# Will this change to a Trainium2 kernel pass its check?

The kernel runs 3 model parts in a row (internlm, longf, tinymoe) on the 8 cores of one Trainium2 chip. It is written with Tile and Bass and kept as a source tree under src/, which a build step joins into one file. The check builds it, runs it in the instruction-level simulator with the race detector on, and compares the outputs with a reference. The source before the change passes.

## The change

~~~diff
--- a/src/longf/plan.py
+++ b/src/longf/plan.py
@@ -43,6 +43,7 @@
         self.norms = s.take("norms", [P, len(NORMS), WIDTH], BF16, "attn2-ffn2")
         s = k.area(GATHERED, GATHERED + 12_288)
         self.near_parts = [s.take("near_parts", [NEAR, CORES, width], BF16, "attn2-crit2") for width in NEAR_PARTS]
+        self.xT_last = k.arena.sbuf("x2T_last", [P, STEPS, P], BF16, GATHERED + 10_240, "ffn2")
         s = k.area(Y_ALL, Y_ALL + 4096)
         self.near_sum = s.take("near_sum", [NEAR, WIDTH], F32, "crit2")
         s = k.area(WORK_END - 1760, WORK_END)
--- a/src/longf/tokens.py
+++ b/src/longf/tokens.py
@@ -1,13 +1,13 @@
 from src.common.evac import copy
 from src.common.pe import cut, flip
 from src.common.types import BF16, P
-from src.longf.config import FIRST_TILE, SOURCE_CORES, STEPS
+from src.longf.config import FIRST_TILE, SOURCE_CORES, STEPS, TILES
 def rows_of(before, j):
     return before.y_all[FIRST_TILE + j][:, 0:SOURCE_CORES, :].rearrange("t r c -> t (r c)")
 def keep_rows(k, plan, before, j):
     k.nc.sync.dma_start(out=plan.x_rows[j * P : (j + 1) * P, :], in_=rows_of(before, j))
 def flip_tokens(k, plan, before, j):
-    plan.flipped[j] = plan.xT.take()
+    plan.flipped[j] = plan.xT_last if j == TILES - 1 else plan.xT.take()
     bank = k.flips.take("flip", [P, STEPS, P], BF16)
     flip(k.nc, bank, cut(rows_of(before, j)), k.consts.ident)
     copy(k.nc, "dve", plan.flipped[j][:], bank[:])
--- a/src/score.py
+++ b/src/score.py
@@ -3,8 +3,8 @@
 q J10 J11 K0 J12 F2 S0 J13 R3
 J20 T0 J21 K1 V0 J22 F3 S1 J23 R4 C
 J30 T1 J31 K2 V1 J32 F4 S2 J33
-J40 T2 J41 K3 V2 J42 S3 J43 y3 O1 T3
-K4 V3 O2 O0 S4 O3
+J40 T2 J41 K3 V2 J42 S3 J43 y3 T3
+K4 V3 O1 O2 O0 S4 O3
 """
 CROSSING = """
 X0 P0 H0 X1 P1 H1 Q0 N y2
@@ -12,11 +12,12 @@
 LONGF = """
 X2 x1 U1@1 U2@1 U3@1 P2 H2 a0 n0 T4 a1 a2 V4 g0 g1
 n1 x2 E1@2 g2 g3 y2
-n2 n3 n4 n5 O4 B M w0 t0 v0 w1 X3 P3 H3 t1 v1
-n6 Q1 w2 x3 U4@3 U0@3 Y0@3 E2@3 w3 t2 v2 y4 t3 v3 W o0
+n2 n3 n4 n5 n6 O4 B M w0 Q1 y8
 """
 TINYMOE = """
-m0 m1 L0 m2 A0 Y1 Y2 L1 o1 D0 A1 E3 Y3 L2 o2 D1 A2 E4 Y4 D2
-u0 u1 u2 d0 d1 d2 d3 d4 d5 o3 L3 A3 D3 L4 A4 D4 Z0 o4 Z1 Z2
+m0 x3 U4@3 U0@3 Y0@3 E2@3 m1 L0 m2 A0
+t0 v0 w1 X3 P3 H3 t1 v1 w2 t2 v2 w3 Y1 t3 v3 Y2 W o0
+L1 D0 A1 E3 Y3 L2 o1 D1 A2 E4 Y4 D2 o2
+L3 A3 u0 u1 u2 D3 d0 d1 d2 d3 d4 d5 o3 L4 A4 D4 Z0 o4 Z1 Z2
 """
 
--- a/src/tinymoe/plan.py
+++ b/src/tinymoe/plan.py
@@ -35,7 +35,7 @@
         s = k.area(Y_ALL - 256, Y_ALL)
         self.gain = s.take("gain3", [P, STEPS // 2, 2], BF16, "attn2-moe2")
         self.gates = s.take("gates", [TOKENS, EXPERTS], BF16, "attn2-moe2")
-        s = k.area(GATHERED, GATHERED + 12_288)
+        s = k.area(GATHERED, GATHERED + 10_240)
         self.parts = s.take("parts3", [TOKENS, CORES, COLUMNS], F32, "ffn2-out")
         self.y_all = s.take("y3_all", [TOKENS, CORES, COLUMNS], BF16, "ffn2-out")
         self.total = s.take("total3", [TOKENS, COLUMNS], BF16, "ffn2-out")
~~~

## Review

The diff moves the last flipped token tile of longf out of xT into a fixed buffer x2T_last at GATHERED + 10_240, and shortens the tinymoe area to end there. This look follows the first hunk: where do xT, near_parts and the other tiles of src/longf/plan.py lie, and with which life spans?

~~~text
$ cat -n src/longf/plan.py | sed -n '1,70p'
1	from src.common.arena import D, Ring
2	from src.common.memory import BIASES, EARLY, GATHERED, LATE, WEIGHTS2, WORK, WORK_END, X_OWN, Y_ALL
3	from src.common.types import BF16, CORES, F32, P
4	from src.longf.config import HALF, HEADS, HIDDEN_STEPS, NEAR, NEAR_PARTS, NEAR_TILES, NORMS, OWN, QKV, ROWS, STEPS, TILES, TOKENS, WIDTH
5	class Plan:
6	    def __init__(self, k):
7	        a = k.arena
8	        s = k.area(WEIGHTS2, X_OWN)
9	        self.w_qkv = s.take("w2_qkv", [P, STEPS, QKV], BF16, "load-attn2")
10	        self.w_o = s.take("w2_o", [P, STEPS, WIDTH], BF16, "load-ffn2")
11	        self.w_up = s.take("w2_up", [P, STEPS, HIDDEN_STEPS * P], BF16, "load-ffn2")
12	        self.w_down = s.take("w2_down", [P, HIDDEN_STEPS, WIDTH], BF16, "load-ffn2")
13	        s = k.area(BIASES, WORK)
14	        self.rows = s.take("rows", [ROWS, WIDTH], BF16, "load-ffn2")
15	        self.b_up = s.take("b_up", [HIDDEN_STEPS, P], BF16, "load-ffn2")
16	        self._attention(k)
17	        self._near(k)
18	        self._own(k)
19	    def _attention(self, k):
20	        s = k.area(EARLY, LATE)
21	        self.weights = s.ring("weights2", [P, 3, P], BF16, 4, "attn2-crit2")
22	        self.weightsT = s.ring("weights2T", [P, 3, P], BF16, 4, "attn2-crit2")
23	        self.small = s.ring("small2", [P, 4, HEADS], F32, 4, "attn2-crit2")
24	        self.qkv = s.take("qkv2", [P, TILES, QKV], BF16, "attn2-crit2")
25	        self.qkT = s.take("qk2T", [P, 2, TOKENS], BF16, "attn2-crit2")
26	        s = k.area(WORK, WORK_END - 1760)
27	        self.mix = s.take("mix2", [P, TOKENS], BF16, "attn2-ffn2")
28	        self.mix_all = s.take("mix2_all", [P, CORES, OWN], BF16, "attn2-ffn2")
29	        self.near_wide = s.take("near_wide", [NEAR, WIDTH], BF16, "crit2")
30	        self.weighted, self.flipped = {}, {}
31	    def _near(self, k):
32	        s = k.area(LATE, LATE + 12_288)
33	        self.xT = s.ring("x2T", [P, STEPS, P], BF16, 2, "attn2")
34	        self.near_mix = s.take("near_mix", [P, NEAR], BF16, "attn2-crit2")
35	        self.near_mix_all = s.take("near_mix_all", [P, CORES, NEAR], BF16, "attn2-crit2")
36	        self.near_mask = s.take("near_mask", [NEAR, NEAR_TILES * P], BF16, "attn2-crit2")
37	        self.picks = [s.take("pick", [P, NEAR], BF16, "attn2-crit2") for _ in range(2)]
38	        self.near_hidden = s.take("near_hidden", [P, HIDDEN_STEPS, NEAR], BF16, "crit2")
39	        self.near_mid = s.take("near_mid", [NEAR, WIDTH], BF16, "crit2")
40	        self.near_midT = s.take("near_midT", [P, STEPS, NEAR], BF16, "crit2")
41	        self.near_part = [s.take("near_part", [NEAR, width], BF16, "crit2") for width in NEAR_PARTS]
42	        s = k.area(D + 1536, GATHERED)
43	        self.norms = s.take("norms", [P, len(NORMS), WIDTH], BF16, "attn2-ffn2")
44	        s = k.area(GATHERED, GATHERED + 12_288)
45	        self.near_parts = [s.take("near_parts", [NEAR, CORES, width], BF16, "attn2-crit2") for width in NEAR_PARTS]
46	        s = k.area(Y_ALL, Y_ALL + 4096)
47	        self.near_sum = s.take("near_sum", [NEAR, WIDTH], F32, "crit2")
48	        s = k.area(WORK_END - 1760, WORK_END)
49	        self.near_y = s.take("near_y", [NEAR, WIDTH], BF16, "crit2-out")
50	        self.scratch = s.ring("scratch2", [P, 24], F32, 2, "crit2-ffn2")
51	    def _own(self, k):
52	        s = k.area(Y_ALL + 12_288, BIASES)
53	        self.part = s.take("part2", [P, CORES, STEPS, OWN], BF16, "ffn2")
54	        self.mid = s.take("mid2", [P, HALF], BF16, "ffn2")
55	        self.midT = s.take("mid2T", [P, STEPS, OWN], BF16, "ffn2")
56	        s = k.area(X_OWN, Y_ALL)
57	        self.sum = s.take("sum2", [P, HALF], F32, "ffn2")
58	        self.total = s.take("total2", [P, STEPS, OWN], BF16, "ffn2")
59	        s = k.area(WEIGHTS2, WEIGHTS2 + 4608)
60	        self.hidden = s.take("hidden2", [P, HIDDEN_STEPS, TOKENS], BF16, "ffn2-out")
61	        self.wide = s.take("wide2", [P, HALF], BF16, "ffn2-out")
62	        self.y = s.take("y2", [P, HALF], BF16, "ffn2-out")
63	        s = k.area(GATHERED + 12_288, GATHERED + 20_480)
64	        self.midT_all = s.take("mid2T_all", [P, CORES, STEPS, OWN], BF16, "attn2-ffn2")
65	        self.x_own = s.take("x2_own", [P, HALF], BF16, "attn2-ffn2")
66	        self.biases = s.take("biases", [P, HIDDEN_STEPS + STEPS], BF16, "attn2-ffn2")
67	        self.eighth = s.take("b_down_eighth", [P, STEPS], F32, "attn2-ffn2")
68	        s = k.area(D + 28_672, D + 36_864)
69	        self.parts = s.take("parts2", [P, CORES, STEPS * OWN], BF16, "attn2-ffn2")
70	        self.x_rows = k.nc.dram_tensor("x2_rows", [TOKENS, WIDTH], BF16)
~~~

Plan lines 31-45 put the ring x2T at LATE with two slots and phase attn2, and near_parts at GATHERED with phase attn2-crit2, while the diff gives x2T_last phase ffn2 beside it. The names GATHERED, LATE and X_OWN come from src/common/memory.py by line 2. Which offsets do they hold?

~~~text
$ cat -n src/common/memory.py | sed -n '1,60p'
1	from src.common.arena import C, D, END
2	from src.common.program import CONSTANTS_END
3	WEIGHTS2 = CONSTANTS_END
4	X_OWN = WEIGHTS2 + 23_040
5	Y_ALL = X_OWN + 2560
6	BIASES = Y_ALL + 5 * 4096
7	WORK = BIASES + 1792
8	WORK_END = END
9	EARLY = C
10	LATE = C + 12_288
11	GATHERED = D + 8192
~~~

Plan lines 33 and 45 name the neighbours of the new tile, yet not how a phase label is used, nor which other tiles sit at GATHERED. This look takes the name GATHERED and the call k.arena.sbuf from the first hunk: which lines of src/ place a tile there, and where are sbuf, area and the phase list defined?

~~~text
$ grep -rnE 'GATHERED|def sbuf|def area|def take|def ring|attn2"|PHASES|^STEPS|^TILES|^NEAR|^TOKENS|^COLUMNS|^EXPERTS' src
src/tinymoe/config.py:1:TOKENS = 96
src/tinymoe/config.py:4:EXPERTS = 5
src/tinymoe/config.py:6:STEPS = WIDTH // 128
src/tinymoe/config.py:8:COLUMNS = WIDTH // 8
src/tinymoe/plan.py:2:from src.common.memory import GATHERED, WORK, WORK_END, Y_ALL
src/tinymoe/plan.py:38:        s = k.area(GATHERED, GATHERED + 12_288)
src/internlm/config.py:1:TOKENS = 640
src/internlm/config.py:3:TILES = TOKENS // 128
src/internlm/config.py:8:STEPS = WIDTH // 128
src/internlm/config.py:13:COLUMNS = 256
src/internlm/plan.py:2:from src.common.memory import BIASES, GATHERED, WORK, WORK_END, X_OWN, Y_ALL
src/internlm/plan.py:18:        self.mix_all = [a.sbuf("mix_all", [P, CORES, QUERIES, P], BF16, GATHERED + 4096 * i, "load-proj1") for i in tiles]
src/internlm/plan.py:20:        self.y = Ring(a, "y", [P, COLUMNS], BF16, D, 3, "proj1-attn2")
src/internlm/plan.py:22:        self.y_all = [a.sbuf("y_all", [P, CORES, COLUMNS], BF16, Y_ALL + 4096 * ORDER.index(i), "load-attn2") for i in tiles]
src/common/arena.py:8:PHASES = ("load", "attn1", "proj1", "attn2", "crit2", "ffn2", "moe", "moe2", "out")
src/common/arena.py:21:        first, last = (PHASES.index(x) for x in (life.split("-") * 2)[:2])
src/common/arena.py:30:    def sbuf(self, name, shape, dtype, at, life):
src/common/arena.py:45:    def take(self, name, shape, dtype, life):
src/common/arena.py:47:    def ring(self, name, shape, dtype, count, life):
src/common/arena.py:52:    def take(self, name, shape, dtype):
src/common/arena.py:61:    def take(self):
src/common/memory.py:11:GATHERED = D + 8192
src/common/program.py:25:    def area(self, start=CONSTANTS_END, end=END):
src/longf/config.py:1:TOKENS = 512
src/longf/config.py:3:TILES = TOKENS // 128
src/longf/config.py:7:STEPS = WIDTH // 128
src/longf/config.py:18:NEAR = 96
src/longf/config.py:19:NEAR_TILES = 3
src/longf/config.py:20:NEAR_PARTS = (512, 256)
src/longf/near.py:8:COLUMNS = (slice(0, NEAR_PARTS[0]), slice(NEAR_PARTS[0], WIDTH))
src/longf/plan.py:2:from src.common.memory import BIASES, EARLY, GATHERED, LATE, WEIGHTS2, WORK, WORK_END, X_OWN, Y_ALL
src/longf/plan.py:9:        self.w_qkv = s.take("w2_qkv", [P, STEPS, QKV], BF16, "load-attn2")
src/longf/plan.py:33:        self.xT = s.ring("x2T", [P, STEPS, P], BF16, 2, "attn2")
src/longf/plan.py:42:        s = k.area(D + 1536, GATHERED)
src/longf/plan.py:44:        s = k.area(GATHERED, GATHERED + 12_288)
src/longf/plan.py:63:        s = k.area(GATHERED + 12_288, GATHERED + 20_480)
~~~

GATHERED is D + 8192 and LATE is C + 12_288; arena.py lines 8-47 hold the phase list, where ffn2 comes after attn2 and crit2. Three tile groups start at GATHERED: longf, tinymoe and internlm mix_all. How does arena.py refuse overlaps, and what are C, D and END?

~~~text
$ cat -n src/common/arena.py | sed -n '1,75p'
1	from math import prod
2	from src.common.types import BYTES
3	SLOT = 36_864
4	A, B, C, D = (n * SLOT for n in range(4))
5	SMALL = 4 * SLOT
6	END = 212_800
7	BANK = 2048
8	PHASES = ("load", "attn1", "proj1", "attn2", "crit2", "ffn2", "moe", "moe2", "out")
9	def size_of(shape, dtype):
10	    return -(-prod(shape[1:]) * BYTES[dtype] // 32) * 32
11	class Arena:
12	    def __init__(self, tc, stack):
13	        self.pool = stack.enter_context(tc.sbuf_pool(name="arena", bufs=1))
14	        self.banks = stack.enter_context(tc.psum_pool(name="banks", bufs=1))
15	        self.spots = []
16	        self.count = 0
17	    def fresh(self, name):
18	        self.count += 1
19	        return f"{name}_{self.count}"
20	    def claim(self, name, at, size, life):
21	        first, last = (PHASES.index(x) for x in (life.split("-") * 2)[:2])
22	        assert at % 32 == 0 and at + size <= END, (name, at, size)
23	        for other, lo, hi, since, until in self.spots:
24	            clash = at < hi and lo < at + size and first <= until and since <= last
25	            assert not clash, f"{name} and {other} share bytes"
26	        self.spots.append((name, at, at + size, first, last))
27	    def put(self, name, shape, dtype, at):
28	        label = self.fresh(name)
29	        return self.pool.tile(list(shape), dtype, name=label, tag=label, offset=at)
30	    def sbuf(self, name, shape, dtype, at, life):
31	        self.claim(name, at, size_of(shape, dtype), life)
32	        return self.put(name, shape, dtype, at)
33	    def psum(self, name, shape, dtype, bank):
34	        assert bank + -(-prod(shape[1:]) * BYTES[dtype] // BANK) <= 8, name
35	        label = self.fresh(name)
36	        return self.banks.tile(list(shape), dtype, name=label, tag=label, offset=bank * BANK)
37	class Area:
38	    def __init__(self, arena, start, end):
39	        self.arena, self.at, self.end = arena, start, end
40	    def _room(self, name, shape, dtype, count=1):
41	        at = self.at
42	        self.at += size_of(shape, dtype) * count
43	        assert self.at <= self.end, f"{name} ends at {self.at}, past {self.end}"
44	        return at
45	    def take(self, name, shape, dtype, life):
46	        return self.arena.sbuf(name, shape, dtype, self._room(name, shape, dtype), life)
47	    def ring(self, name, shape, dtype, count, life):
48	        return Ring(self.arena, name, shape, dtype, self._room(name, shape, dtype, count), count, life)
49	class Banks:
50	    def __init__(self, arena, banks, width=1):
51	        self.arena, self.places, self.turn = arena, banks[::width], 0
52	    def take(self, name, shape, dtype):
53	        bank = self.places[self.turn % len(self.places)]
54	        self.turn += 1
55	        return self.arena.psum(name, shape, dtype, bank)
56	class Ring:
57	    def __init__(self, arena, name, shape, dtype, at, count, life):
58	        self.arena, self.name, self.shape, self.dtype, self.at, self.count, self.turn = arena, name, list(shape), dtype, at, count, 0
59	        self.size = size_of(shape, dtype)
60	        arena.claim(name, at, self.size * count, life)
61	    def take(self):
62	        at = self.at + self.size * (self.turn % self.count)
63	        self.turn += 1
64	        return self.arena.put(self.name, self.shape, self.dtype, at)
~~~

Arena lines 17-36 show that claim refuses two tiles whose byte ranges and declared phase spans both overlap, and that put gives each tile its own tag and a fixed offset, so bytes may be shared when the phase spans do not overlap. Hazards named: x2T_last over near_parts, x2T_last over the tinymoe group, a third x2T ring slot reuse, and the score order. Which lines write and read flipped, near_parts and parts3?

~~~text
$ grep -rnE 'flipped|near_parts|xT\b|rows_of|keep_rows|flip_tokens|x_rows|parts3|plan\.parts|^WIDTH|^P =|^CORES|FIRST_TILE =|near_mask|plan\.picks|near_sum' src
src/tinymoe/tokens.py:6:def flip_tokens(k, plan, rows):
src/tinymoe/config.py:2:WIDTH = 1536
src/tinymoe/output.py:13:    link.scatter(plan.parts[:], plan.part[:], "R t (S c) -> S t R c")
src/tinymoe/output.py:16:        k.nc.vector.tensor_reduce(plan.total[:], plan.parts[:].rearrange("t r c -> t c r"), FREE, ALU.add)
src/tinymoe/plan.py:39:        self.parts = s.take("parts3", [TOKENS, CORES, COLUMNS], F32, "ffn2-out")
src/schedule.py:53:            "F": lambda i: tokens1.flip_tokens(k, p, i),
src/schedule.py:65:        def flip_tokens(j):
src/schedule.py:66:            tokens2.keep_rows(k, p, self.one, j)
src/schedule.py:67:            tokens2.flip_tokens(k, p, self.one, j)
src/schedule.py:70:            self.connect([t[:] for t in (p.near_mix_all, *p.near_parts, *last)], 5, "near")
src/schedule.py:103:            "X": flip_tokens,
src/schedule.py:134:            lambda: tokens3.flip_tokens(k, p, rows),
src/internlm/tokens.py:19:def flip_tokens(k, plan, i):
src/internlm/tokens.py:20:    xT = plan.flipped[i] = plan.xT.take()
src/internlm/tokens.py:25:        copy(k.nc, engine, xT[:, half * HALF : (half + 1) * HALF, :], bank[:])
src/internlm/config.py:2:WIDTH = 2048
src/internlm/plan.py:17:        self.xT = Ring(a, "xT", [P, STEPS, P], BF16, D, 2, "attn1")
src/internlm/plan.py:39:        self.flipped, self.projected, self.heads, self.weighted = {}, {}, {}, {}
src/internlm/qkv.py:8:    out, xT, size = plan.projected[i], plan.flipped[i], STEPS // CHUNKS
src/internlm/qkv.py:15:            k.nc.tensor.matmul(out[:, at : at + width], lhsT=xT[:, s, :], rhs=rhs, start=start, stop=stop, skip_group_check=True)
src/common/types.py:8:P = 128
src/common/types.py:9:CORES = 8
src/longf/tokens.py:5:def rows_of(before, j):
src/longf/tokens.py:7:def keep_rows(k, plan, before, j):
src/longf/tokens.py:8:    k.nc.sync.dma_start(out=plan.x_rows[j * P : (j + 1) * P, :], in_=rows_of(before, j))
src/longf/tokens.py:9:def flip_tokens(k, plan, before, j):
src/longf/tokens.py:10:    plan.flipped[j] = plan.xT.take()
src/longf/tokens.py:12:    flip(k.nc, bank, cut(rows_of(before, j)), k.consts.ident)
src/longf/tokens.py:13:    copy(k.nc, "dve", plan.flipped[j][:], bank[:])
src/longf/config.py:2:WIDTH = 768
src/longf/config.py:16:FIRST_TILE = 1
src/longf/near.py:7:from src.longf.tokens import rows_of
src/longf/near.py:12:    for n, pick in enumerate(plan.picks):
src/longf/near.py:15:    nc.gpsimd.memset(plan.near_mask[:], 0.0)
src/longf/near.py:16:    keep(nc, plan.near_mask[:], 1, ALU.is_ge, WINDOW - 1, -2, MASKED)
src/longf/near.py:17:    keep(nc, plan.near_mask[:], -1, ALU.is_ge, WINDOW + 1, 2, MASKED)
src/longf/near.py:24:    wide_chain(k, out, [bias, *((pick[:], rows_of(before, n)) for n, pick in enumerate(plan.picks))], True, False)
src/longf/near.py:54:    for columns, part, parts, engine in zip(COLUMNS, plan.near_part, plan.near_parts, ("act", "dve")):
src/longf/near.py:59:    for columns, parts, engine in zip(COLUMNS, plan.near_parts, (k.nc.vector, k.nc.gpsimd)):
src/longf/near.py:60:        add_parts(engine, plan.near_sum[:, columns], parts[:])
(52 lines in all)
~~~

The grep, cut at 40 of 52 lines, shows near.py using near_parts at lines 54 and 59 and summing its tiles at line 60, schedule.py 65-70 calling flip_tokens and handing near_parts to connect, and output.py 13-16 for parts3; longf readers of flipped were not all shown. Which letter runs which step, and in what order are the links made?

~~~text
$ cat -n src/schedule.py | sed -n '1,80p'
1	import re
2	from contextlib import ExitStack
3	from src import score
4	from src.common.exchange import exchange
5	from src.common.pe import keep_warm
6	from src.common.program import Program
7	from src.common.types import F32, P
8	from src.internlm import attention as attention1
9	from src.internlm import loads as loads1
10	from src.internlm import output as output1
11	from src.internlm import qkv as qkv1
12	from src.internlm import tokens as tokens1
13	from src.internlm.config import STEPS as STEPS1
14	from src.internlm.config import TILES as TILES1
15	from src.internlm.plan import Plan as Plan1
16	from src.longf import attention as attention2
17	from src.longf import loads as loads2
18	from src.longf import near, own
19	from src.longf import qkv as qkv2
20	from src.longf import tokens as tokens2
21	from src.longf.plan import Plan as Plan2
22	from src.tinymoe import experts as experts3
23	from src.tinymoe import loads as loads3
24	from src.tinymoe import output as output3
25	from src.tinymoe import tokens as tokens3
26	from src.tinymoe.plan import Plan as Plan3
27	QUARTER = STEPS1 // 4
28	class Schedule:
29	    def __init__(self, k):
30	        self.k, self.core, self.pool_core = k, k.nc.sync.partition_id(), k.nc.gpsimd.partition_id()
31	        self.one, self.two, self.three = Plan1(k), Plan2(k), Plan3(k)
32	        self.links = ExitStack()
33	        self.link = self.mark = None
34	        self.steps = self.internlm() | self.longf() | self.tinymoe()
35	    def connect(self, outs, sends, stream=None):
36	        self.links.close()
37	        self.link = self.links.enter_context(exchange(self.k.tc, outs, sends, stream))
38	    def play(self, words):
39	        for word in words.split():
40	            name, numbers, mark = re.fullmatch(r"([A-Za-z])(\d*)(?:@(\d+))?", word).groups()
41	            self.mark = mark and int(mark)
42	            self.steps[name](*map(int, numbers))
43	    def load(self, loads):
44	        self.k.stream.load(loads, self.mark)
45	    def begin(self):
46	        self.load(loads1.first_loads(self.k, self.one))
47	        self.connect([t[:] for t in self.one.mix_all[:-1] + self.one.y_all[:-1]], 2 * (TILES1 - 1))
48	    def internlm(self):
49	        k, p = self.k, self.one
50	        return {
51	            "I": lambda: self.load(loads1.output_loads(k, p)),
52	            "R": lambda i: tokens1.statistics(k, p, i, self.pool_core),
53	            "F": lambda i: tokens1.flip_tokens(k, p, i),
54	            "G": lambda c: tokens1.fold_gain(k, p, c),
55	            "J": lambda i, q: qkv1.project(k, p, i, range(q * QUARTER, (q + 1) * QUARTER)),
56	            "K": lambda i: qkv1.flip_heads(k, p, i),
57	            "S": lambda i: attention1.weigh(k, p, i),
58	            "T": lambda i: attention1.flip_weights(k, p, i),
59	            "V": lambda i: attention1.mix_values(k, self.link, p, i),
60	            "O": lambda i: output1.project_out(k, self.link, p, i),
61	            "U": lambda i: output1.store_output(k, p, i),
62	        }
63	    def longf(self):
64	        k, p = self.k, self.two
65	        def flip_tokens(j):
66	            tokens2.keep_rows(k, p, self.one, j)
67	            tokens2.flip_tokens(k, p, self.one, j)
68	        def near_links():
69	            last = (self.one.mix_all[-1], self.one.y_all[-1])
70	            self.connect([t[:] for t in (p.near_mix_all, *p.near_parts, *last)], 5, "near")
71	        def last_links():
72	            arrivals = (p.mix_all, p.midT_all, p.parts, self.three.parts, self.three.y_all)
73	            self.connect([t[:] for t in arrivals] + [p.y_rows[:, :]], 6, "last")
74	        group = attention2.near_group()
75	        tile = attention2.tile_group
76	        near_steps = (
77	            lambda: near.begin_projection(k, p, self.one),
78	            lambda: near.end_projection(k, p),
79	            lambda: near.flip_mid(k, p),
80	            lambda: near.lift(k, p),
~~~

Lines 1-80 of schedule.py hold the internlm and the first longf steps, and the diff moves letters of the LONGF and TINYMOE lists such as X3, P3, H3 and Q1. This look follows flip_tokens at lines 103 and 134: what do the remaining letters run, and what do the marks after the at sign mean?

~~~text
$ cat -n src/schedule.py | sed -n '81,160p'
81	            lambda: near.begin_lower(k, p),
82	            lambda: near.lower(k, self.link, p),
83	            lambda: near.finish(k, p),
84	        )
85	        near_attention = (
86	            lambda: attention2.weigh(k, p, group),
87	            lambda: attention2.flip_weights(k, p, group),
88	            lambda: (attention2.mix_values(k, p, group, p.near_mix[:]), attention2.gather_near(self.link, p)),
89	        )
90	        own_steps = (
91	            lambda: attention2.scatter_own(self.link, p),
92	            lambda: own.project(k, p),
93	            lambda: own.gather_mid(k, self.link, p),
94	            lambda: own.scatter_parts(self.link, p),
95	            lambda: (own.finish(k, self.link, p), own.store_output(k, p)),
96	        )
97	        return {
98	            "x": lambda n: k.marks.mark(n),
99	            "C": lambda: k.consts.late(),
100	            "y": lambda n: keep_warm(k.nc, k.flips.take("warm", [P, 512], F32)[:], p.w_o[:, 0, 0:512], 2 * n),
101	            "N": lambda: near.constants(k, p),
102	            "g": lambda n: near.spread_norm(k, p, n),
103	            "X": flip_tokens,
104	            "P": lambda j: qkv2.project(k, p, j),
105	            "H": lambda j: qkv2.flip_heads(k, p, j),
106	            "Q": lambda n: (near_links, last_links)[n](),
107	            "q": lambda: self.load(loads2.head_loads(k, p, self.pool_core)),
108	            "b": lambda: self.load(loads2.bias_loads(k, p, self.core)),
109	            "r": lambda: self.load(loads2.row_loads(k, p)),
110	            "B": lambda: self.load(loads2.step_bias_loads(k, p)),
111	            "W": lambda: self.load(loads2.own_loads(k, p, self.core)),
112	            "w": lambda j: attention2.weigh(k, p, tile(j)),
113	            "t": lambda j: attention2.flip_weights(k, p, tile(j)),
114	            "v": lambda j: attention2.mix_values(k, p, tile(j), p.mix[:, j * 128 : (j + 1) * 128]),
115	            "a": lambda n: near_attention[n](),
116	            "n": lambda n: near_steps[n](),
117	            "o": lambda n: own_steps[n](),
118	            "u": lambda f: own.lift(k, p, f),
119	            "d": lambda s: own.lower(k, p, s),
120	        }
121	    def tinymoe(self):
122	        k, p = self.k, self.three
123	        rows = self.two.near_y[:]
124	        sums, hidden = {}, {}
125	        def lift(x):
126	            sums[x] = experts3.lift(k, p, x)
127	        def gate(x):
128	            hidden[x] = experts3.gate(k, p, x, sums[x])
129	        def lower(x):
130	            if x == 0:
131	                self.sums = experts3.output_banks(k)
132	            experts3.lower(k, p, x, hidden[x], self.sums)
133	        token_steps = (
134	            lambda: tokens3.flip_tokens(k, p, rows),
135	            lambda: tokens3.scales(k, p, rows),
136	            lambda: tokens3.factors(k, p),
137	        )
138	        last_steps = (
139	            lambda: (output3.partial(k, p, self.sums, rows), output3.scatter(self.link, p)),
140	            lambda: output3.gather(k, self.link, p),
141	            lambda: output3.store(k, p),
142	        )
143	        return {
144	            "M": lambda: self.load(loads3.small_loads(k, p)),
145	            "E": lambda x: self.load(loads3.lift_loads(k, p, x)),
146	            "Y": lambda x: self.load(loads3.lower_loads(k, p, x)),
147	            "m": lambda n: token_steps[n](),
148	            "L": lift,
149	            "A": gate,
150	            "D": lower,
151	            "Z": lambda n: last_steps[n](),
152	        }
153	def run(tc, ins, outs, stack):
154	    with tc.manual_schedule():
155	        s = Schedule(Program(tc, ins, outs, stack))
156	        s.begin()
157	        for words in (score.INTERNLM, score.CROSSING, score.LONGF, score.TINYMOE):
158	            s.play(words)
159	        s.links.close()
~~~

Lines 97-151 map X to flip_tokens, n6 to near.finish and Q1 to last_links with two.parts, three.parts and three.y_all; the at sign sets self.mark, which self.load passes to stream.load. In the new score X3, P3, H3, t, v and W follow Q1, n6, m0, E2, L0 and A0. Where does tinymoe/plan.py place its expert weights and working tiles, and with which phases?

~~~text
$ cat -n src/tinymoe/plan.py | sed -n '1,50p'
1	from src.common.arena import A, B, C, D
2	from src.common.memory import GATHERED, WORK, WORK_END, Y_ALL
3	from src.common.types import BF16, CORES, F32, P
4	from src.tinymoe.config import COLUMNS, EXPERTS, HIDDEN, HIDDEN_STEPS, SOURCE_WIDTH, STEPS, TOKENS, WIDTH
5	MATRIX = 12_288
6	PLACES = (
7	    (A, "attn1-moe", A + 2 * MATRIX, "attn1-moe"),
8	    (B, "load-moe", B + 2 * MATRIX, "load-moe"),
9	    (C + MATRIX, "ffn2-moe", C, "moe"),
10	    (A, "moe2", A + 2 * MATRIX, "moe2"),
11	    (B, "moe2", B + 2 * MATRIX, "moe2"),
12	)
13	class Plan:
14	    def __init__(self, k):
15	        a = k.arena
16	        self.gate, self.up, self.down = [], [], []
17	        for lift, lift_life, lower, lower_life in PLACES:
18	            self.gate.append(a.sbuf("gate", [P, STEPS, HIDDEN], BF16, lift, lift_life))
19	            self.up.append(a.sbuf("up", [P, STEPS, HIDDEN], BF16, lift + MATRIX, lift_life))
20	            self.down.append(a.sbuf("down", [P, HIDDEN_STEPS, WIDTH], BF16, lower, lower_life))
21	        s = k.area(Y_ALL, Y_ALL + 12_288)
22	        self.hT = s.take("hT", [P, STEPS, TOKENS], BF16, "moe-moe2")
23	        self.root = s.take("root3", [P, TOKENS], F32, "moe-moe2")
24	        self.factor = s.take("factor", [P, EXPERTS, TOKENS], F32, "moe-moe2")
25	        self.gated = s.ring("gated", [P, HIDDEN_STEPS, TOKENS], F32, 2, "moe-moe2")
26	        self.lifted = s.ring("lifted", [P, HIDDEN_STEPS, TOKENS], F32, 2, "moe-moe2")
27	        self.hidden = s.ring("hidden3", [P, HIDDEN_STEPS, TOKENS], BF16, 2, "moe-moe2")
28	        s = k.area(WORK + 13_824, WORK_END - 1760)
29	        self.mean_square = s.take("mean_square3", [TOKENS, 1], F32, "moe")
30	        self.scale = s.take("scale3", [TOKENS, 1], F32, "moe")
31	        self.high = s.take("high", [TOKENS, 1], BF16, "moe")
32	        self.low = s.take("low", [TOKENS, 1], F32, "moe")
33	        self.scales = s.take("scales", [TOKENS, 2, TOKENS], BF16, "moe")
34	        self.junk = a.sbuf("junk3", [TOKENS, SOURCE_WIDTH], BF16, D, "moe")
35	        s = k.area(Y_ALL - 256, Y_ALL)
36	        self.gain = s.take("gain3", [P, STEPS // 2, 2], BF16, "attn2-moe2")
37	        self.gates = s.take("gates", [TOKENS, EXPERTS], BF16, "attn2-moe2")
38	        s = k.area(GATHERED, GATHERED + 12_288)
39	        self.parts = s.take("parts3", [TOKENS, CORES, COLUMNS], F32, "ffn2-out")
40	        self.y_all = s.take("y3_all", [TOKENS, CORES, COLUMNS], BF16, "ffn2-out")
41	        self.total = s.take("total3", [TOKENS, COLUMNS], BF16, "ffn2-out")
42	        self.part = a.sbuf("part3", [TOKENS, WIDTH], F32, C, "moe2-out")
~~~

Lines 5-42 of tinymoe/plan.py put gate 2 at C + 12_288, the bytes of the x2T ring, and hT at Y_ALL, on bytes that near_sum and an early y_all tile also use. Two further hazards: X3 now follows E2 and m0, and X3 reads y_all[4], an arrival of the near link, after Q1 closes that link. What does the exchange wait for at entry and close?

~~~text
$ cat -n src/common/exchange.py | sed -n '1,80p'
1	from contextlib import contextmanager
2	from src.common.types import CHIP
3	class Exchange:
4	    def __init__(self, handle):
5	        self.handle, self.used = handle, 0
6	    def _send(self, out, src, **pattern):
7	        sem = self.handle.sems[self.used]
8	        self.used += 1
9	        got = self.handle.remote_dma_broadcast_einops(out, src, remote_sem=sem, **pattern)
10	        self.handle.wait_inc(sem, got, acquire=[out])
11	    def gather(self, out, src, pattern, **sizes):
12	        self._send(out, src, repeat=pattern, sizes=sizes)
13	    def scatter(self, out, src, pattern, **sizes):
14	        self._send(out, src, rearrange=pattern, sizes=sizes)
15	@contextmanager
16	def exchange(tc, outs, sends, stream=None):
17	    with tc.collective(replica_groups=CHIP, shared_outs=outs, sems=sends, stream=stream) as handle:
18	        yield Exchange(handle)
~~~

Exchange lines 6-18 give each send its own semaphore and call wait_inc with the destination as acquire, inside tc.collective, so those lines do not tell what closing does. The open question is whether a tile received before the close is still safely read by X3 afterwards. Where does lib/ define collective, its close and wait_inc?

~~~text
$ grep -rnE 'def collective|def wait_inc|shared_outs|class .*Collective|acquire: ' lib/concourse
(library or docs, not printed)
~~~

The grep pointed to lib/concourse/tile.py 603-1076 for the collective class, with no body printed, so closing stays open. The placement of hT, root and factor at Y_ALL bears on m0, m2, L0 and A0 now preceding X3, and D0 now precedes o1. What index does ORDER give y_all[4], and which PSUM banks does each step take?

~~~text
$ grep -rnE 'ORDER|Banks\(|\.psum\(|output_banks|\.(flips|wide|sums|spare|banks|work|own|scores|lifts|outs)\b.*take\(' src
src/tinymoe/tokens.py:7:    bank = k.flips.take("flip", [P, SOURCE_STEPS, TOKENS], BF16)
src/tinymoe/tokens.py:22:    root = k.sums.take("root", [P, TOKENS], F32)
src/tinymoe/tokens.py:25:    factor = k.sums.take("factor", [P, EXPERTS, TOKENS], F32)
src/tinymoe/experts.py:7:        bank = k.lifts.take("lift", [P, HIDDEN_STEPS, TOKENS], F32)
src/tinymoe/experts.py:27:def output_banks(k):
src/tinymoe/experts.py:28:    return [k.arena.psum("down3", [TOKENS, BANK_COLUMNS], F32, bank) for bank in (1, 6, 7)][: WIDTH // BANK_COLUMNS]
src/schedule.py:100:            "y": lambda n: keep_warm(k.nc, k.flips.take("warm", [P, 512], F32)[:], p.w_o[:, 0, 0:512], 2 * n),
src/schedule.py:131:                self.sums = experts3.output_banks(k)
src/internlm/tokens.py:23:        bank = k.flips.take("flip", [P, HALF, P], BF16)
src/internlm/plan.py:5:ORDER = (1, 2, 3, 4, 0)
src/internlm/plan.py:22:        self.y_all = [a.sbuf("y_all", [P, CORES, COLUMNS], BF16, Y_ALL + 4096 * ORDER.index(i), "load-attn2") for i in tiles]
src/internlm/qkv.py:35:    bank = k.flips.take("flip", [P, TURNED, P], BF16)
src/common/arena.py:55:        return self.arena.psum(name, shape, dtype, bank)
src/common/program.py:13:        self.flips = Banks(self.arena, [0, 1])
src/common/program.py:14:        self.pairs = Banks(self.arena, [2, 3])
src/common/program.py:15:        self.wide = Banks(self.arena, [2, 3, 4, 5], width=2)
src/common/program.py:16:        self.turns = Banks(self.arena, [5, 4])
src/common/program.py:17:        self.mixes = Banks(self.arena, [5])
src/common/program.py:18:        self.heads = Banks(self.arena, [6])
src/common/program.py:19:        self.outputs = Banks(self.arena, [7])
src/common/program.py:20:        self.near = Banks(self.arena, [2, 3], width=2)
src/common/program.py:21:        self.scores = Banks(self.arena, [4, 5])
src/common/program.py:22:        self.sums = Banks(self.arena, [6, 7])
src/common/program.py:23:        self.lifts = Banks(self.arena, [2, 3, 4, 5])
src/common/program.py:24:        self.lone = Banks(self.arena, [0])
src/longf/tokens.py:11:    bank = k.flips.take("flip", [P, STEPS, P], BF16)
src/longf/near.py:27:        out = k.sums.take("spread", [P, columns.stop - columns.start], F32)
src/longf/near.py:37:    bank = k.flips.take("flip", [P, STEPS, NEAR], BF16)
src/longf/near.py:41:    bank = k.sums.take("near_hidden", [P, HIDDEN_STEPS, NEAR], F32)
src/longf/plan.py:61:        self.wide = s.take("wide2", [P, HALF], BF16, "ffn2-out")
src/longf/own.py:12:    out = k.lifts.take("out2", [P, HALF], F32)
src/longf/own.py:26:    bank = k.lifts.take("hidden2", [P, TOKENS], F32)
src/longf/own.py:30:    bank = k.lifts.take("down2", [P, TOKENS], F32)
src/longf/attention.py:23:    out = k.scores.take("score2", [group.count, width], F32)
src/longf/attention.py:40:        bank = k.flips.take("flip", [P, len(group.keys), group.count], BF16)
src/longf/attention.py:47:    sums = k.sums.take("mix2", [P, group.count], F32)
src/longf/qkv.py:7:    out = k.sums.take("qkv2", [P, QKV], F32)
src/longf/qkv.py:12:    bank = k.flips.take("flip", [P, 2, P], BF16)
~~~

ORDER (1, 2, 3, 4, 0) gives y_all[4] index 3, so Y_ALL + 12_288, above the hT group; banks 1, 6, 7 of down3 are taken at D0, after v3, and the own.py takes in this listing come from lifts, banks 2-5. The earlier grep pointed to lib/concourse/tile.py 603-727. How do entry and close of a collective treat shared_outs, bytes and later reads?

~~~text
$ cat -n lib/concourse/tile.py | sed -n '603,682p'
(library or docs, not printed)
~~~

The docstring at lib/concourse/tile.py 603-682 showed that data readiness is declared through the acquire= and acquire_for_writing= arguments of wait_inc; what closing does to later reads was not in those lines, so it stays open. Order and offsets favour a pass: n6 precedes X3 on the shared near_parts bytes, and ORDER keeps y_all[4] clear of hT. Does the changed kernel pass the check?

## Verdict

1. The change moves X3 behind n6, Q1, E2, m0 and A0, and puts its tile in x2T_last.
2. Formerly X3 used the x2T ring at LATE. Gate 2 lies at C + 12_288, the same bytes (memory.py 10, tinymoe/plan.py 9), and E2 came after P3. E2 now comes first, but X3 no longer writes there; X0-X2 and P2 precede E2.
3. x2T_last takes 6 * 128 * 2 = 1536 bytes from GATHERED + 10_240. The second near_parts tile takes 8 * 256 * 2 = 4096 from GATHERED + 8192, so bytes are shared. n6 sums near_parts (near.py 59-60) before X3 in program order; Tile likely makes the copy wait for the sum over that second tile.
4. parts3, y3_all and total3 take 6144 + 3072 + 384 = 9600 bytes, below 10_240, so the arrivals of tinymoe miss x2T_last.
5. X3 reads y_all[4] at Y_ALL + 12_288 (ORDER, internlm/plan.py 5 and 22). The tinymoe area ends there and near_sum lies below it.
6. X3 now reads after Q1 closes the near link. wait_inc acquires the tile; the effect of closing is open, likely harmless.
7. down3 holds banks 1, 6, 7 from D0, after v3; o1 takes its output from lifts, banks 2-5.
8. Y2 overwrites C after v3. Marks and queues were not read and stay open; the loads are written in score order, so a cycle is unlikely. The byte sharing of step 3 weighs most and comes out ordered.

Forecast: passes.

## The check

~~~text
tile_stack_internlm_longf_tinymoe.py: 36 modules, 1151 lines
Relative error of output 0 in the simulator: 3.731e-03
Relative error of output 1 in the simulator: 7.224e-03
Relative error of output 2 in the simulator: 8.281e-03
1 passed
~~~

## What the pass rests on

The check passed, so the n6-before-X3 order and the byte choices held in the run. Safety rests mostly on the last flipped tile no longer using the ring at LATE, where gate 2 of tinymoe/plan.py line 9 is loaded by E2 before X3. Which instructions of src/tinymoe/experts.py read gate 2, and in which step?

~~~text
$ cat -n src/tinymoe/experts.py | sed -n '1,45p'
1	from src.common.pe import chain
2	from src.common.types import ALU, F32, FN, P
3	from src.tinymoe.config import BANK_COLUMNS, EXPERTS, HIDDEN_STEPS, STEPS, TOKENS, WIDTH
4	def lift(k, plan, x):
5	    sums = []
6	    for w in (plan.gate[x], plan.up[x]):
7	        bank = k.lifts.take("lift", [P, HIDDEN_STEPS, TOKENS], F32)
8	        for f in range(HIDDEN_STEPS):
9	            chain(k.nc, bank[:, f, :], [(w[:, s, f * P : (f + 1) * P], plan.hT[:, s, :]) for s in range(STEPS)])
10	        sums.append(bank)
11	    return sums
12	def gate(k, plan, x, sums):
13	    nc = k.nc
14	    gated, lifted, hidden = plan.gated.take(), plan.lifted.take(), plan.hidden.take()
15	    wide = [P, HIDDEN_STEPS, TOKENS]
16	    nc.vector.tensor_tensor(gated[:], sums[0][:], plan.root[:].unsqueeze(1).to_broadcast(wide), ALU.mult)
17	    nc.scalar.activation(gated[:], gated[:], FN.Silu)
18	    nc.vector.tensor_tensor(lifted[:], sums[1][:], plan.factor[:, x, :].unsqueeze(1).to_broadcast(wide), ALU.mult)
19	    nc.vector.tensor_tensor(hidden[:], gated[:], lifted[:], ALU.mult)
20	    return hidden
21	def lower(k, plan, x, hidden, sums):
22	    for f in range(HIDDEN_STEPS):
23	        for c, bank in enumerate(sums):
24	            columns = plan.down[x][:, f, c * BANK_COLUMNS : (c + 1) * BANK_COLUMNS]
25	            first, last = (x, f) == (0, 0), (x, f) == (EXPERTS - 1, HIDDEN_STEPS - 1)
26	            k.nc.tensor.matmul(bank[:], lhsT=hidden[:, f, :], rhs=columns, start=first, stop=last)
27	def output_banks(k):
28	    return [k.arena.psum("down3", [TOKENS, BANK_COLUMNS], F32, bank) for bank in (1, 6, 7)][: WIDTH // BANK_COLUMNS]
~~~

Lines 4-9 of experts.py show that lift reads gate[x] by matmul chains over the STEPS slices, so L2 reads gate 2, and L2 stands after X3 in the new score. This try puts the last flipped tile back on the x2T ring. Does the check then find gate 2 overwritten before L2 reads it?

x2T_last keeps the tokens flipped by X3 away from LATE. Without it, the fourth take of the ring x2T gives slot 1, bytes C + 12_288 + 1536 to C + 12_288 + 3072, which lie in gate 2 (placed at C + 12_288, 12_288 bytes long). E2 loads that matrix before X3 in the score, and L2 reads it after X3. The copy of X3 should therefore replace part of the weights, and the matmuls of lift in L2 should read bytes last written through x2T: a bad read.

~~~diff
--- a/src/longf/tokens.py
+++ b/src/longf/tokens.py
@@ -7,7 +7,7 @@
 def keep_rows(k, plan, before, j):
     k.nc.sync.dma_start(out=plan.x_rows[j * P : (j + 1) * P, :], in_=rows_of(before, j))
 def flip_tokens(k, plan, before, j):
-    plan.flipped[j] = plan.xT_last if j == TILES - 1 else plan.xT.take()
+    plan.flipped[j] = plan.xT.take()
     bank = k.flips.take("flip", [P, STEPS, P], BF16)
     flip(k.nc, bank, cut(rows_of(before, j)), k.consts.ident)
     copy(k.nc, "dve", plan.flipped[j][:], bank[:])
~~~

Likely a bad read in the simulator: a PE matmul of L2 that reads the gate tile of expert 2 should be reported as potentially conflicting with an x2T tile. The build should succeed.

~~~text
tile_stack_internlm_longf_tinymoe.py: 36 modules, 1151 lines
E   concourse.bass_interp.DeadlockException: Deadlock detected!
E   Tile x2T_275_1663 (needed by I-1671, InstTensorCopy from src/common/evac.py:6) is waiting for a slot of tag 'x2T_275' (without tag= or offset=, a tile's tag is its name) of pool 'arena' (bufs=1); live tiles on the bytes of that tag's free slots: gate_83_197.
E   If tiles on the same bytes must be live at the same time, give one of them other bytes, for example with offset= or a larger ring window.
Core 0 deadlocked waiting for tile slot x2T_275_1663 (space=SB, bytes=196608, tag=Some("x2T_275_arena_97")) in I-1671
(cores stuck: [0]; every core's waits and its program are in check.log)
1 failed
~~~

## Why

In src/longf/tokens.py the changed kernel puts the last flipped tile in x2T_last at GATHERED + 10_240, clear of gate 2, which E2 loads before X3 and L2 reads after it. That kernel passed. With xT.take() restored, Tile's scheduler deadlocked at the build: an x2T tile, needed by the copy at evac.py:6, waited for a slot on bytes where a gate tile was live. The message names no expert; the offsets and the score point to gate 2. The runs do not isolate n6 before X3 or the tinymoe area's new end.

The verdict was right; the try slipped in expecting the copy to overwrite gate 2. It waited instead, and no core ran.

In this kernel the x2T ring held with X3 before E2 and failed with X3 after E2, where x2T_last held.

Read before the verdict: src/longf/plan.py:1-70, src/common/memory.py:1-60, src/common/arena.py:1-75, src/schedule.py:1-80, src/schedule.py:81-160, src/tinymoe/plan.py:1-50, src/common/exchange.py:1-80, lib/concourse/tile.py:603-682.
